# Will this change to a Trainium2 kernel pass its check?

The kernel runs 3 model parts in a row (fastc, vitl, phimoe) on the 8 cores of one Trainium2 chip. It is written with Tile and Bass and kept as a source tree under src/, which a build step joins into one file. The check builds it, runs it in the instruction-level simulator with the race detector on, and compares the outputs with a reference. The source before the change passes.

## The change

~~~diff
--- a/src/common/consts.py
+++ b/src/common/consts.py
@@ -26,7 +26,7 @@
         self.ones = ctx.fixed("ones", [P, 512])
         nc.vector.memset(self.ones, 1.0)
         self.identity32 = ctx.fixed("identity32", [P, P], F32)
-        nc.vector.tensor_copy(self.identity32, self.identity)
+        nc.scalar.copy(self.identity32, self.identity)
         self.zeros = ctx.fixed("zeros", [P, 512])
         nc.gpsimd.memset(self.zeros, 0.0)
         self.last_of_65 = ctx.fixed("last_of_65", [P, 65])
--- a/src/common/context.py
+++ b/src/common/context.py
@@ -33,6 +33,8 @@
             self.tc.no_sync_barrier()
         for step in work:
             step()
+    def pin(self, ins):
+        return self.tc.keep_in_program_order(ins)
     def free(self, *tiles):
         self.arena.free(*tiles)
 
--- a/src/common/matmul.py
+++ b/src/common/matmul.py
@@ -6,7 +6,7 @@
     return last
 def transpose(ctx, out, in_):
     rows = in_.shape[0]
-    ctx.nc.tensor.transpose(out, in_, ctx.consts.identity[0:rows, 0:rows])
+    return ctx.nc.tensor.transpose(out, in_, ctx.consts.identity[0:rows, 0:rows])
 def columns(ctx, name, rows, count):
     from_psum = ctx.ps(name + "_t", [P, count], BF16)
     transpose(ctx, from_psum, rows)
--- a/src/common/vectors.py
+++ b/src/common/vectors.py
@@ -37,9 +37,9 @@
         self.turned = True
         ctx, nc = self.ctx, self.ctx.nc
         ps = ctx.ps("vector_cols", [P, P], BF16)
-        transpose(ctx, ps, self.raw)
+        ctx.pin(transpose(ctx, ps, self.raw))
         self.narrow, self.wide = ctx.fixed("columns_bf", [P, self.count]), ctx.fixed("columns", [P, self.count], F32)
-        nc.vector.tensor_copy(self.wide, ps[:, 0:self.count])
+        ctx.pin(nc.vector.tensor_copy(self.wide, ps[:, 0:self.count]))
         nc.vector.tensor_copy(self.narrow, ps[:, 0:self.count])
         ctx.free(ps, self.raw)
         self.cols = {k: self.wide[:, lo:lo + n] for k, (lo, n) in self.where.items()}
--- a/src/fastc/attention.py
+++ b/src/fastc/attention.py
@@ -2,14 +2,14 @@
 from src.common.matmul import keep_warm
 from src.common.softmax import Attention, Block, heads
 from src.fastc.config import A, B, E, EXTRA, FIRST_A, HEADS, N, PAD
-from src.fastc.qkv import BY_RECEIVER, arrived, paired_weights, send
+from src.fastc.qkv import BY_RECEIVER, arrived, send
 from src.fastc.stages import add_product, normed
 def receive_mix(ctx):
     ga, gb = ctx.sb("got_a", [E, HEADS, A + 2 * PAD]), ctx.sb("got_b", [E, HEADS, B + 2 * PAD])
     ctx.exchange.prepare(ga[:, :, :], gb[:, :, :])
     return ga, gb
 def send_qkv(ctx, state, parts):
-    pairs, sources = paired_weights(ctx), []
+    pairs, sources = ctx.keep["qk_pairs"], []
     for part in parts:
         h = normed(ctx, state, part, "a")
         sources += send(ctx, state, h, pairs, A if part.first else B)
--- a/src/fastc/ffn.py
+++ b/src/fastc/ffn.py
@@ -24,5 +24,6 @@
             ctx.stream.done(*(f"{which}up{i}" for i in range(HID // UP)))
         add_product(ctx, part, [hid[:, m, :] for m in range(HID // P)], down, state.rows[f"b_{which}down"], 0.5)
         ctx.free(h, hid)
+        ctx.gap("fastc " + which, pinned=False)
     ctx.stream.done(*(f"{which}down{i}" for i in range(HID // DOWN)))
 
--- a/src/fastc/layer.py
+++ b/src/fastc/layer.py
@@ -32,7 +32,6 @@
 def run(ctx, state, parts):
     received = Received(ctx)
     ffn(ctx, state, parts, "f1")
-    ctx.gap("fastc ffn", pinned=False)
     attention(ctx, state, parts, received)
     ctx.gap("fastc conv")
     convolution(ctx, state, parts)
--- a/src/fastc/qkv.py
+++ b/src/fastc/qkv.py
@@ -8,12 +8,11 @@
         self.tiles = [ctx.sb(f"got_{k}{n}", [p, HEADS, n]) for n in (A, B) for k, p in (("qk", P), ("v", E))]
         ctx.exchange.prepare(*(t[:, :, :] for t in self.tiles))
 def paired_weights(ctx):
-    out = ctx.sb("qk_pairs", [P, KD, HEADS, P])
+    out = ctx.keep["qk_pairs"] = ctx.sb("qk_pairs", [P, KD, HEADS, P])
     for i, name in enumerate(("fq", "fk")):
         w = ctx.stream.get(name)
-        ctx.nc.vector.tensor_copy(out[:, :, :, i * E:(i + 1) * E], w[:, :, :].rearrange("p t (h e) -> p t h e", e=E))
+        ctx.pin(ctx.nc.vector.tensor_copy(out[:, :, :, i * E:(i + 1) * E], w[:, :, :].rearrange("p t (h e) -> p t h e", e=E)))
     ctx.stream.done("fq", "fk")
-    return out
 def send(ctx, state, h, pairs, rows):
     nc, v = ctx.nc, ctx.stream.get("fv")
     ones, out = ctx.consts.ones[:, 0:rows], []
--- a/src/schedule.py
+++ b/src/schedule.py
@@ -1,5 +1,5 @@
 from src.common.consts import Consts
-from src.fastc import layer as fastc, plan as fastc_plan, prepare as fastc_prepare
+from src.fastc import layer as fastc, plan as fastc_plan, prepare as fastc_prepare, qkv as fastc_qkv
 from src.phimoe import layer as phimoe, plan as phimoe_plan, prepare as phimoe_prepare
 from src.vitl import attention as vitl_attention, layer as vitl, plan as vitl_plan, prepare as vitl_prepare
 GATES = ["fo", "vo0", "vup7"]
@@ -25,7 +25,7 @@
         keep["every"] = vitl_attention.receive_rows(ctx)
     def before_phimoe():
         keep["keys"] = phimoe_prepare.turned_keys(ctx)
-    ctx.fill["fastc ffn"] = [lambda: state.more_taps(ctx)]
+    ctx.fill["fastc f1"] = [state.rest.turn, lambda: fastc_qkv.paired_weights(ctx), lambda: state.more_taps(ctx)]
     ctx.fill["fastc qkv"] = [lambda: state.more_tables(ctx)]
     ctx.fill["fastc mix"] = [before_vitl]
     def publish_y0():
~~~

## Review

The diff moves the weight pairing, the vector turn and the tap work into a fill keyed "fastc f1" and adds a method pin next to gap. The first question is how gap runs its fill and what pinned=False does in src/common/context.py.

~~~text
$ cat -n src/common/context.py | sed -n '1,60p'
1	from dataclasses import dataclass, field
2	from concourse import mybir
3	BF16, F32 = mybir.dt.bfloat16, mybir.dt.float32
4	ACT = mybir.ActivationFunctionType
5	ALU = mybir.AluOpType
6	AXIS = mybir.AxisListType
7	P = 128
8	CORES = 8
9	@dataclass
10	class Ctx:
11	    tc: object
12	    ins: dict
13	    outs: list
14	    arena: object
15	    small: object
16	    stream: object = None
17	    exchange: object = None
18	    consts: object = None
19	    keep: dict = field(default_factory=dict)
20	    fill: dict = field(default_factory=dict)
21	    @property
22	    def nc(self):
23	        return self.tc.nc
24	    def sb(self, name, shape, dtype=BF16):
25	        return self.arena.sb(name, shape, dtype)
26	    def fixed(self, name, shape, dtype=BF16):
27	        return self.arena.sb(name, shape, dtype, space="fixed")
28	    def ps(self, name, shape, dtype=F32):
29	        return self.arena.ps(name, shape, dtype)
30	    def gap(self, name, pinned=True):
31	        work = self.fill.pop(name, [])
32	        if work and pinned:
33	            self.tc.no_sync_barrier()
34	        for step in work:
35	            step()
36	    def free(self, *tiles):
37	        self.arena.free(*tiles)
~~~

Lines 30 to 35 of src/common/context.py answer it: gap pops its list, so the fill runs once, after the first part, and pinned=False omits no_sync_barrier. The diff changes src/schedule.py; which calls come before and after the fill there?

~~~text
$ cat -n src/schedule.py | sed -n '1,60p'
1	from src.common.consts import Consts
2	from src.fastc import layer as fastc, plan as fastc_plan, prepare as fastc_prepare
3	from src.phimoe import layer as phimoe, plan as phimoe_plan, prepare as phimoe_prepare
4	from src.vitl import attention as vitl_attention, layer as vitl, plan as vitl_plan, prepare as vitl_prepare
5	GATES = ["fo", "vo0", "vup7"]
6	def run(ctx):
7	    pid = ctx.nc.sync.partition_id()
8	    x = fastc_prepare.load_x(ctx, pid)
9	    state, keep = fastc.State(ctx), ctx.keep
10	    ctx.consts = Consts(ctx)
11	    vitl_loads = vitl_plan.loads(ctx.ins, phimoe_plan.early(ctx.ins))
12	    ctx.stream.add([*fastc_plan.loads(ctx.ins), *vitl_loads, *phimoe_plan.loads(ctx.ins)])
13	    ctx.consts.load_edges(ctx, pid)
14	    keep["vitl_vectors"], keep["phimoe_vectors"] = vitl_prepare.vectors(ctx), phimoe_prepare.vectors(ctx)
15	    ctx.nc.gpsimd.keepalive_nop([ctx.nc.gpsimd.lower_ap(ctx.stream.get("f1down1"))])
16	    state.loads(ctx)
17	    keep["vitl_vectors"].load()
18	    keep["phimoe_vectors"].load()
19	    keep["rope_rows"] = phimoe_prepare.rope_rows(ctx)
20	    def before_vitl():
21	        keep["vitl_vectors"].turn()
22	        keep["phimoe_vectors"].turn()
23	        keep["folded"] = vitl_prepare.fold(ctx, keep["vitl_vectors"])
24	    def receive_rows():
25	        keep["every"] = vitl_attention.receive_rows(ctx)
26	    def before_phimoe():
27	        keep["keys"] = phimoe_prepare.turned_keys(ctx)
28	    ctx.fill["fastc ffn"] = [lambda: state.more_taps(ctx)]
29	    ctx.fill["fastc qkv"] = [lambda: state.more_tables(ctx)]
30	    ctx.fill["fastc mix"] = [before_vitl]
31	    def publish_y0():
32	        keep["y0"].append(fastc.result(ctx, state, x[1]))
33	        with ctx.exchange.behind(keep["every"][:, :, :, :]):
34	            fastc.publish(ctx, keep["y0"])
35	    ctx.fill["vitl rows"] = [before_phimoe, publish_y0, lambda: state.free(ctx)]
36	    ctx.fill["fastc conv"] = [receive_rows]
37	    fastc.run(ctx, state, x)
38	    keep["y0"] = [fastc.result(ctx, state, x[0])]
39	    ends, y1 = vitl.run(ctx, keep["y0"][0])
40	    def publish_y1():
41	        with ctx.exchange.behind(ends[:, :, :]):
42	            vitl.publish(ctx, y1)
43	    ctx.fill["phimoe qkv"] = [publish_y1]
44	    phimoe.run(ctx, ends)
~~~

src/schedule.py lines 6 to 37 show the fill registered before fastc.run, and state.more_taps as the old fill; uses of state.rest are not shown there. The diff turns state.rest through src/common/vectors.py: what does turn touch, and is it idempotent?

~~~text
$ cat -n src/common/vectors.py | sed -n '1,60p'
1	import math
2	from src.common.context import BF16, F32, P
3	from src.common.matmul import transpose
4	from src.common.stream import load
5	class Vectors:
6	    def __init__(self, ctx, tag, columns, rows):
7	        nc, self.ctx = ctx.nc, ctx
8	        raw = self.raw = ctx.fixed("vector_rows", [P, P])
9	        nc.vector.memset(raw, 0.0)
10	        at, self.where, moves = 0, {}, []
11	        for name, n, parts in columns:
12	            moves += [(raw[at:at + n, span], view) for span, view in parts]
13	            self.where[name] = (at, n)
14	            at += n
15	        self.count, self.turned = at, False
16	        self.loads = [(tag + "_columns", raw, moves)]
17	        self.line, self.rows, at, moves = None, {}, 0, []
18	        if rows:
19	            sizes = [sum(math.prod(v.shape) for v in views) for _, views in rows]
20	            self.line = ctx.fixed("row_vectors", [P, sum(sizes)])
21	            nc.gpsimd.memset(self.line, 0.0)
22	            for (name, views), n in zip(rows, sizes):
23	                self.rows[name], row = self.line[:, at:at + n], self.line[0:1, at:at + n]
24	                if len(views) == 1:
25	                    moves.append((row, views[0].unsqueeze(0)))
26	                else:
27	                    steps = row.rearrange("o (h i e) -> o i h e", i=len(views), e=views[0].shape[1])
28	                    moves += [(steps[:, i], v.unsqueeze(0)) for i, v in enumerate(views)]
29	                at += n
30	            self.loads.append((tag + "_rows", self.line, moves))
31	    def load(self):
32	        for name, tile, moves in self.loads:
33	            load(self.ctx.tc, self.ctx.nc.gpsimd, name, tile, moves)
34	    def turn(self):
35	        if self.turned:
36	            return
37	        self.turned = True
38	        ctx, nc = self.ctx, self.ctx.nc
39	        ps = ctx.ps("vector_cols", [P, P], BF16)
40	        transpose(ctx, ps, self.raw)
41	        self.narrow, self.wide = ctx.fixed("columns_bf", [P, self.count]), ctx.fixed("columns", [P, self.count], F32)
42	        nc.vector.tensor_copy(self.wide, ps[:, 0:self.count])
43	        nc.vector.tensor_copy(self.narrow, ps[:, 0:self.count])
44	        ctx.free(ps, self.raw)
45	        self.cols = {k: self.wide[:, lo:lo + n] for k, (lo, n) in self.where.items()}
46	        self.bf = {k: self.narrow[:, lo:lo + n] for k, (lo, n) in self.where.items()}
47	    def free(self):
48	        self.ctx.free(self.narrow, self.wide, *([self.line] if self.line is not None else []))
~~~

The schedule lines left the owner of state.rest open. The diff names ctx.stream.get and ctx.stream.done in qkv.py and ffn.py; which places in src call the stream, turn, rest, more_taps or pin-like ordering functions?

~~~text
$ grep -rnE 'stream\.(get|done|add)|\.rest\b|\.turn\b|\.turn\(|more_taps|keep_in_program_order|no_sync_barrier|def get|def done' src
src/vitl/attention.py:63:        w = [ctx.stream.get(f"vo{r // 4}")[:, r % 4, at] for r in range(CORES)]
src/vitl/attention.py:67:    ctx.stream.done("vo0", "vo1")
src/vitl/ffn.py:6:    nc, get, cols = ctx.nc, ctx.stream.get, vectors.cols
src/vitl/ffn.py:25:            ctx.stream.done(f"vup{m // per}")
src/vitl/ffn.py:34:            ctx.stream.done(f"vdown{m // per}")
src/vitl/prepare.py:12:    nc, w, g = ctx.nc, ctx.stream.get("vqkv"), vectors.cols["g_a"]
src/vitl/prepare.py:28:    ctx.stream.done("vqkv")
src/schedule.py:12:    ctx.stream.add([*fastc_plan.loads(ctx.ins), *vitl_loads, *phimoe_plan.loads(ctx.ins)])
src/schedule.py:15:    ctx.nc.gpsimd.keepalive_nop([ctx.nc.gpsimd.lower_ap(ctx.stream.get("f1down1"))])
src/schedule.py:21:        keep["vitl_vectors"].turn()
src/schedule.py:22:        keep["phimoe_vectors"].turn()
src/schedule.py:28:    ctx.fill["fastc ffn"] = [lambda: state.more_taps(ctx)]
src/common/stream.py:39:    def get(self, name):
src/common/stream.py:42:    def done(self, *names):
src/common/context.py:33:            self.tc.no_sync_barrier()
src/common/softmax.py:26:        self.ctx, self.scale, self.turn = ctx, scale, 0
src/common/softmax.py:34:        self.turn += 1
src/common/softmax.py:35:        return self.first[self.turn % 2]
src/common/softmax.py:83:            ctx.tc.keep_in_program_order(ctx.nc.scalar.preload_act_table_set("natural_log_exp_and_others"))
src/phimoe/layer.py:8:    nc, w = ctx.nc, ctx.stream.get("po")
src/phimoe/layer.py:18:    ctx.stream.done("po")
src/phimoe/project.py:21:    nc, wq, wkv = ctx.nc, ctx.stream.get("pq"), ctx.stream.get("pkv")
src/phimoe/project.py:25:    ctx.stream.done("pq", "pkv")
src/phimoe/attention.py:39:    nc, v = ctx.nc, ctx.stream.get("pv")
src/phimoe/attention.py:46:    ctx.stream.done("pv")
src/phimoe/prepare.py:17:    nc, k = ctx.nc, ctx.stream.get("pk")
src/phimoe/prepare.py:25:    ctx.stream.done("pk")
src/fastc/layer.py:13:        self.rest = vectors(ctx)
src/fastc/layer.py:15:        self.rest.load()
src/fastc/layer.py:18:        self.rows = self.first.rows | self.rest.rows
src/fastc/layer.py:20:        for v in self.first, self.rest:
src/fastc/layer.py:22:                v.turn()
src/fastc/layer.py:26:    def more_taps(self, ctx):
src/fastc/layer.py:31:        self.rest.free()
src/fastc/conv.py:9:    nc, w, rows, halves = ctx.nc, ctx.stream.get("pw1"), h.shape[2], []
src/fastc/conv.py:50:    ctx.stream.done("pw1")
src/fastc/conv.py:52:    w = ctx.stream.get("pw2")
src/fastc/conv.py:58:    ctx.stream.done("pw2")
src/fastc/attention.py:17:    ctx.stream.done("fv")
src/fastc/attention.py:51:    o = ctx.stream.get("fo")
(48 lines in all)
~~~

vectors.py lines 34 to 48: turn is guarded by self.turned, transposes on the tensor engine, copies on vector and frees raw. stream.get and done are defined in stream.py lines 39 and 42. How does the stream place and issue weight loads, and what does get or done trigger?

~~~text
$ cat -n src/common/stream.py | sed -n '1,60p'
1	from src.common.context import BF16
2	SLOTS = 8
3	DONE = 16
4	class Load:
5	    def __init__(self, name, *parts, shape=None):
6	        self.name = name
7	        self.parts = parts if shape else [(slice(None), parts[0])]
8	        self.shape = shape or parts[0].shape
9	def load(tc, queue, name, tile, parts):
10	    sem = tc.alloc_semaphore(name)
11	    with tc.tile_critical(name=name, done={(sem, DONE * len(parts)): [tile]}):
12	        for dst, src in parts:
13	            queue.dma_start(out=dst, in_=src).then_inc(sem, DONE)
14	class Stream:
15	    def __init__(self, tc, arena, queue, gates):
16	        self.tc, self.arena, self.queue, self.todo, self.tiles, self.issued = tc, arena, queue, [], {}, 0
17	        self.gates = list(gates)
18	        self.sems = [tc.alloc_semaphore(f"stream{i}") for i in range(SLOTS)]
19	    def add(self, loads):
20	        self.todo += loads
21	        self.pump()
22	    def pump(self):
23	        while self.todo and self.todo[0].name not in self.gates:
24	            load = self.todo[0]
25	            tile = self.arena.sb(load.name, load.shape, BF16, space="ring", must=False)
26	            if tile is None:
27	                return
28	            self.todo.pop(0)
29	            sem = self.sems[self.issued % SLOTS]
30	            self.issued += 1
31	            with self.tc.tile_critical(name=load.name, done={(sem, DONE * len(load.parts)): [tile]}):
32	                for at, view in load.parts:
33	                    self.queue.dma_start(out=tile[at], in_=view).then_inc(sem, DONE)
34	            self.tiles[load.name] = tile
35	    def pass_gate(self, arrived):
36	        self.gates.pop(0)
37	        self.queue.keepalive_nop([self.queue.lower_ap(arrived)])
38	        self.pump()
39	    def get(self, name):
40	        assert name in self.tiles, f"{name} is not loaded yet; next is {self.todo[0].name if self.todo else None}"
41	        return self.tiles[name]
42	    def done(self, *names):
43	        for n in names:
44	            self.arena.free(self.tiles.pop(n))
45	        self.pump()
~~~

The grep put self.rest in src/fastc/layer.py at lines 13 to 31 and an automatic turn at line 22. In which place do first and rest turn, how is more_taps built, and what follows the ffn call in run?

~~~text
$ cat -n src/fastc/layer.py | sed -n '1,60p'
1	from src.common.context import ALU, BF16, CORES, P
2	from src.common.norm import normalize
3	from src.fastc.attention import attention
4	from src.fastc.config import A, B, D, EPS, FIRST_A
5	from src.fastc.conv import convolution
6	from src.fastc.ffn import ffn
7	from src.fastc.qkv import Received
8	from src.fastc.prepare import first_vectors, output_affine, rope_raw, rope_table, tap_matrices, vectors
9	class State:
10	    def __init__(self, ctx):
11	        self.first = first_vectors(ctx)
12	        self.first.load()
13	        self.rest = vectors(ctx)
14	    def loads(self, ctx):
15	        self.rest.load()
16	        self.raw = rope_raw(ctx, "cos"), rope_raw(ctx, "sin")
17	        self.g_out, self.b_out = output_affine(ctx)
18	        self.rows = self.first.rows | self.rest.rows
19	    def col(self, name):
20	        for v in self.first, self.rest:
21	            if name in v.where:
22	                v.turn()
23	                return v.cols[name]
24	    def more_tables(self, ctx):
25	        self.tables = rope_table(ctx, "cos", self.raw[0], False), rope_table(ctx, "sin", self.raw[1], True)
26	    def more_taps(self, ctx):
27	        self.taps = tap_matrices(ctx, self.col("taps"))
28	    def free(self, ctx):
29	        ctx.free(self.g_out, self.b_out)
30	        self.first.free()
31	        self.rest.free()
32	def run(ctx, state, parts):
33	    received = Received(ctx)
34	    ffn(ctx, state, parts, "f1")
35	    ctx.gap("fastc ffn", pinned=False)
36	    attention(ctx, state, parts, received)
37	    ctx.gap("fastc conv")
38	    convolution(ctx, state, parts)
39	    ffn(ctx, state, parts, "f2")
40	    return parts
41	def result(ctx, state, part):
42	    nc, rows = ctx.nc, part.rows
43	    n, y = ctx.sb("n", [rows, D]), ctx.sb("y0", [rows, D])
44	    normalize(ctx, n, part.x, EPS)
45	    nc.vector.tensor_tensor(n, n, state.g_out[0:rows, :], ALU.mult)
46	    nc.vector.tensor_tensor(y, n, state.b_out[0:rows, :], ALU.add)
47	    ctx.free(n, part.x)
48	    return y
49	def publish(ctx, ys):
50	    nc = ctx.nc
51	    ya, yb = (nc.dram_tensor(name, [CORES * n, D], BF16) for name, n in (("y0_a", A), ("y0_b", B)))
52	    ctx.exchange.prepare(ya[:, :], yb[:, :], stream="outputs")
53	    ctx.exchange.gather((ys[0][:, :], "R p f -> S (R p) f"), (ys[1][:, :], "R p f -> S (R p) f"))
54	    nc.sync.dma_start(out=ctx.outs[0][FIRST_A:, :], in_=ya[:, :])
55	    nc.sync.dma_start(out=ctx.outs[0][0:FIRST_A, :], in_=yb[:, :])
56	    ctx.free(ys[1])
~~~

stream.py shows eight reused semaphores and a pump at every done; layer.py line 22 turns either vector set on first use. Open hazards: an early get of fq or fk, slot reuse by earlier pumps, fill order, and a blocked queue. From the ffn.py hunk, which weights are freed before the new gap?

~~~text
$ cat -n src/fastc/ffn.py | sed -n '1,40p'
1	from src.common.context import ACT, P
2	from src.common.matmul import accumulate
3	from src.fastc.config import HID, KD
4	from src.fastc.stages import add_product, normed
5	UP, DOWN = 1024, 1024
6	def hidden(ctx, state, h, which):
7	    nc, rows = ctx.nc, h.shape[2]
8	    hid = ctx.sb("hid", [P, HID // P, rows])
9	    bias, per = state.col(f"b_{which}up"), UP // P
10	    for m in range(HID // P):
11	        w = ctx.stream.get(f"{which}up{m // per}")
12	        ps = ctx.ps("pre", [P, rows])
13	        accumulate(nc, ps, [(w[:, k, m % per * P:(m % per + 1) * P], h[:, k, :]) for k in range(KD)])
14	        nc.scalar.activation(hid[:, m, :], ps, ACT.Silu, bias=bias[:, m:m + 1])
15	        ctx.free(ps)
16	    return hid
17	def ffn(ctx, state, parts, which):
18	    per = DOWN // P
19	    down = [ctx.stream.get(f"{which}down{m // per}")[:, m % per, :] for m in range(HID // P)]
20	    for part in parts:
21	        h = normed(ctx, state, part, which)
22	        hid = hidden(ctx, state, h, which)
23	        if not part.first:
24	            ctx.stream.done(*(f"{which}up{i}" for i in range(HID // UP)))
25	        add_product(ctx, part, [hid[:, m, :] for m in range(HID // P)], down, state.rows[f"b_{which}down"], 0.5)
26	        ctx.free(h, hid)
27	    ctx.stream.done(*(f"{which}down{i}" for i in range(HID // DOWN)))
~~~

The stream loads whatever fastc_plan.loads returns, per schedule.py line 12, and frees into an arena space named ring. Which loads precede fq and fk, in which order, and how large is the ring?

~~~text
$ grep -rnE 'Load\(|^def loads|^def early|^(UP|DOWN|HID|KD|D|E|HEADS|A|B)\b.*=|ring|RING|Stream\(|Arena\(|GATES|pass_gate|def (free|sb|ps|_place|place)' src
src/main.py:16:        arena = Arena(tc, stack, ring=106 * KB, fixed=22 * KB, work=60 * KB)
src/main.py:20:        ctx.stream = Stream(tc, arena, tc.nc.sync, schedule.GATES)
src/vitl/config.py:1:D, KD, HID, HEADS, E = 1024, 8, 4096, 16, 64
src/vitl/plan.py:6:def loads(ins, between):
src/vitl/plan.py:9:    out = [Load("vqkv", *parts, shape=[P, KD, 3, MINE])]
src/vitl/plan.py:11:    out += [Load(f"vo{i}", tiled(w["o"][i * D // 2:(i + 1) * D // 2, :])) for i in range(2)]
src/vitl/plan.py:12:    out += [Load(f"vup{i}", tiled(w["up"][:, i * UP_BLOCK:(i + 1) * UP_BLOCK])) for i in range(HID // UP_BLOCK)]
src/vitl/plan.py:13:    return out + [Load(f"vdown{i}", tiled(w["down"][i * DOWN_BLOCK:(i + 1) * DOWN_BLOCK, :])) for i in range(HID // DOWN_BLOCK)]
src/vitl/attention.py:44:    ctx.stream.pass_gate(every[:, :, :, :])
src/schedule.py:5:GATES = ["fo", "vo0", "vup7"]
src/common/arena.py:70:    def sb(self, name, shape, dtype=mybir.dt.bfloat16, space="work", must=True):
src/common/arena.py:80:    def ps(self, name, shape, dtype=mybir.dt.float32):
src/common/arena.py:88:    def free(self, *tiles):
src/common/stream.py:25:            tile = self.arena.sb(load.name, load.shape, BF16, space="ring", must=False)
src/common/stream.py:35:    def pass_gate(self, arrived):
src/common/vectors.py:47:    def free(self):
src/common/context.py:24:    def sb(self, name, shape, dtype=BF16):
src/common/context.py:28:    def ps(self, name, shape, dtype=F32):
src/common/context.py:36:    def free(self, *tiles):
src/common/softmax.py:3:E = 64
src/phimoe/config.py:1:D, KD, E = 2048, 16, 128
src/phimoe/plan.py:7:def early(ins):
src/phimoe/plan.py:8:    return [Load("pk", _cache(ins["phimoe_k_past"]))]
src/phimoe/plan.py:9:def loads(ins):
src/phimoe/plan.py:12:    return [Load("pq", tiled(w["w_q"])), Load("pkv", *kv, shape=[P, 16, 2, P]),
src/phimoe/plan.py:13:            Load("pv", _cache(w["v_past"])), Load("po", tiled(w["w_o"]))]
src/build.py:6:module's names by string (globals(), getattr on a module), assignments to another module's names.
src/build.py:181:    def place(name):
src/fastc/config.py:1:D, KD, HID, HEADS, E = 512, 4, 2048, 8, 64
src/fastc/config.py:3:A, B, PAD, TAPS = 128, 32, 4, 9
src/fastc/layer.py:28:    def free(self, ctx):
src/fastc/plan.py:9:    loads = [Load(f"{which}up{i}", tiled(up, i * UP, (i + 1) * UP)) for i in range(HID // UP)]
src/fastc/plan.py:10:    return loads + [Load(f"{which}down{i}", tiled(down[i * DOWN:(i + 1) * DOWN, :])) for i in range(HID // DOWN)]
src/fastc/plan.py:11:def loads(ins):
src/fastc/plan.py:13:    out = [*ffn(ins, "f1"), Load("fq", tiled(w["q"])), Load("fk", tiled(w["k"])), Load("fv", tiled(w["v"]))]
src/fastc/plan.py:14:    out += [Load("fo", w["o"][:, :].rearrange("(h e) n -> e h n", e=E)), Load("pw1", tiled(w["pw1"])), Load("pw2", tiled(w["pw2"]))]
src/fastc/attention.py:24:    ctx.stream.pass_gate(gb[:, :, :])
src/fastc/attention.py:38:    ctx.stream.pass_gate(received.tiles[3][:, :, :])
src/fastc/ffn.py:5:UP, DOWN = 1024, 1024
~~~

ffn.py lines 23 to 27: up weights are freed only by the part without first, so an early fill frees fq and fk before them; plan.py lines 13 to 14 put gated fo after fv, so that pump would stop. main.py line 16 gives a 106 KB ring and 60 KB work. How does src/common/arena.py place and free a tile?

~~~text
$ cat -n src/common/arena.py | sed -n '1,80p'
1	from concourse import bass, mybir
2	BANK = 2048
3	BANKS = 8
4	BIG = 4096
5	SIZE = {mybir.dt.bfloat16: 2, mybir.dt.float32: 4}
6	class Space:
7	    def __init__(self, lo, hi, big=None):
8	        self.clock, self.free, self.big = 0, [(lo, hi, 0)], big
9	    def _gaps(self):
10	        out = []
11	        for lo, hi, _ in self.free:
12	            if out and out[-1][1] == lo:
13	                out[-1][1] = hi
14	            else:
15	                out.append([lo, hi])
16	        return out
17	    def _oldest(self, n):
18	        best = None
19	        for i in range(len(self.free)):
20	            end, age = self.free[i][0], 0
21	            for lo, hi, freed in self.free[i:]:
22	                if lo != end:
23	                    break
24	                end, age = hi, max(age, freed)
25	                if end - self.free[i][0] >= n:
26	                    if best is None or age < best[0]:
27	                        best = (age, self.free[i][0])
28	                    break
29	        return best and best[1]
30	    def take(self, n):
31	        if self.big and n >= self.big:
32	            start = max((hi - n for lo, hi in self._gaps() if hi - lo >= n), default=None)
33	        else:
34	            start = self._oldest(n)
35	        if start is None:
36	            return None
37	        stop, kept = start + n, []
38	        for lo, hi, freed in self.free:
39	            if hi <= start or lo >= stop:
40	                kept.append((lo, hi, freed))
41	                continue
42	            if lo < start:
43	                kept.append((lo, start, freed))
44	            if hi > stop:
45	                kept.append((stop, hi, freed))
46	        self.free = sorted(kept)
47	        return start
48	    def give(self, lo, n):
49	        self.clock += 1
50	        self.free = sorted([*self.free, (lo, lo + n, self.clock)])
51	    def room(self):
52	        return sum(hi - lo for lo, hi, _ in self.free)
53	class Arena:
54	    def __init__(self, tc, stack, **sizes):
55	        self.tc, self.live, self.count = tc, {}, 0
56	        self.sbuf = stack.enter_context(tc.tile_pool(name="arena", bufs=1))
57	        self.psum = stack.enter_context(tc.tile_pool(name="banks", bufs=1, space=bass.MemoryType.PSUM))
58	        self.spaces, at = {"psum": Space(0, BANKS)}, 0
59	        for name, size in sizes.items():
60	            self.spaces[name] = Space(at, at + size, BIG if name == "work" else None)
61	            at += size
62	    def _name(self, name):
63	        self.count += 1
64	        return f"{name}_{self.count}"
65	    def _bytes(self, shape, dtype):
66	        n = SIZE[dtype]
67	        for d in shape[1:]:
68	            n *= d
69	        return n
70	    def sb(self, name, shape, dtype=mybir.dt.bfloat16, space="work", must=True):
71	        n = -(-self._bytes(shape, dtype) // 32) * 32
72	        at = self.spaces[space].take(n)
73	        if at is None:
74	            assert not must, f"no room for {name} {shape}: {self.spaces[space].room()} bytes free in pieces {self.spaces[space].free}"
75	            return None
76	        name = self._name(name)
77	        tile = self.sbuf.tile(list(shape), dtype, name=name, tag=name, offset=at)
78	        self.live[id(tile)] = (space, at, n, tile)
79	        return tile
80	    def ps(self, name, shape, dtype=mybir.dt.float32):
~~~

The pin of context.py calls tc.keep_in_program_order, whose effect no printed line shows. Where does lib/concourse define or use keep_in_program_order?

~~~text
$ grep -rnE 'keep_in_program_order|def no_sync_barrier|program_order' lib/concourse
(library or docs, not printed)
~~~

arena.py lines 17 to 49 show age-based placement, so freeing fq and fk earlier changes which ring bytes later loads take; no overlap of live tiles follows from take. The grep pointed to lib/concourse/tile.py line 1674 for keep_in_program_order. Does it order a pinned instruction across engines or only among pinned ones?

~~~text
$ cat -n lib/concourse/tile.py | sed -n '1660,1725p'
(library or docs, not printed)
~~~

The docstring at tile.py lines 1675 to 1683 says a pin adds a NoSync edge to the same engine's previous instruction in this block, an edge that points backward. Open from arena.py: work room and release of qk_pairs. What sizes and frees does src/fastc give?

~~~text
$ grep -rnE 'ctx\.(sb|fixed|free|gap)\(|stream\.done|^def ' src/fastc
src/fastc/stages.py:11:def normed(ctx, state, part, which):
src/fastc/stages.py:12:    n = ctx.sb("n", [part.rows, D])
src/fastc/stages.py:15:    h = ctx.sb("h", [P, KD, part.rows])
src/fastc/stages.py:17:    ctx.free(ps, n)
src/fastc/stages.py:19:def add_product(ctx, part, acts, weights, bias, scale=1.0):
src/fastc/stages.py:21:    ones, new = ctx.consts.ones[:, 0:rows], ctx.sb("x", [rows, D], F32)
src/fastc/stages.py:30:        y = ctx.sb("yt", [P, KD, rows], F32)
src/fastc/stages.py:34:        ctx.free(flipped, y)
src/fastc/stages.py:36:    ctx.free(ps, part.x)
src/fastc/config.py:14:def shards():
src/fastc/layer.py:29:        ctx.free(self.g_out, self.b_out)
src/fastc/layer.py:32:def run(ctx, state, parts):
src/fastc/layer.py:35:    ctx.gap("fastc ffn", pinned=False)
src/fastc/layer.py:37:    ctx.gap("fastc conv")
src/fastc/layer.py:41:def result(ctx, state, part):
src/fastc/layer.py:43:    n, y = ctx.sb("n", [rows, D]), ctx.sb("y0", [rows, D])
src/fastc/layer.py:47:    ctx.free(n, part.x)
src/fastc/layer.py:49:def publish(ctx, ys):
src/fastc/layer.py:56:    ctx.free(ys[1])
src/fastc/plan.py:5:def tiled(w, lo=None, hi=None):
src/fastc/plan.py:7:def ffn(ins, which):
src/fastc/plan.py:11:def loads(ins):
src/fastc/conv.py:8:def gated(ctx, bias, h, u, pieces):
src/fastc/conv.py:17:    sig = ctx.sb("sig", [P, KD, rows])
src/fastc/conv.py:25:    ctx.free(gate, value, sig)
src/fastc/conv.py:26:def filtered(ctx, taps, u, first, rows):
src/fastc/conv.py:31:def norm_silu(ctx, conv, gain, bias):
src/fastc/conv.py:33:    rounded, n = ctx.sb("rounded", [P, KD, rows]), ctx.sb("n", [rows, D])
src/fastc/conv.py:39:    back, out = turned(ctx, [(n, rows)], KD), ctx.sb("u2", [P, KD, rows])
src/fastc/conv.py:42:    ctx.free(rounded, n, ps, back, conv)
src/fastc/conv.py:44:def convolution(ctx, state, parts):
src/fastc/conv.py:45:    taps, u = state.taps, ctx.sb("u", [P, KD, WIDE])
src/fastc/conv.py:49:        ctx.free(h)
src/fastc/conv.py:50:    ctx.stream.done("pw1")
src/fastc/conv.py:57:        ctx.free(u2)
src/fastc/conv.py:58:    ctx.stream.done("pw2")
src/fastc/conv.py:59:    ctx.free(u, taps)
src/fastc/attention.py:7:def receive_mix(ctx):
src/fastc/attention.py:8:    ga, gb = ctx.sb("got_a", [E, HEADS, A + 2 * PAD]), ctx.sb("got_b", [E, HEADS, B + 2 * PAD])
src/fastc/attention.py:11:def send_qkv(ctx, state, parts):
(92 lines in all)
~~~

The last lines showed neither the size of taps nor the free of qk_pairs; the output stopped before both. They showed small temporaries n, h and x. Room in work and later ring fragmentation stay open. The run is to answer whether either refuses the kernel, or whether an order edge blocks.

## Verdict

1. The change moves rest.turn, the fq/fk pairing and more_taps into part one's end in ffn, calls ctx.pin at three places (the transpose and one copy in Vectors.turn, the copy in the pairing loop), and moves identity32's copy to the scalar engine.
2. Fill: context.py:31 pops the list, so the second part does not repeat it. vectors.py:35 guards a second turn; layer.py:22 finds it turned.
3. Weights: stream.py:23-34 issues fq, fk and fv until the gate fo (schedule.py:5, plan.py:13-14). The early done reaches that gate and issues nothing, so the order of loads and their semaphore slots stay the same there.
4. Ring: arena.py:17-49 removes taken ranges, so live tiles do not share bytes. Ages of freed ranges change, so later loads may lie elsewhere; a lack of room there that lasts until the load is asked for would show as a failed get. Sizes of later loads were not read: open, weighed as unlikely.
5. Order: tile.py:1674-1704 adds only a backward NoSync edge on one engine, within the block, if an earlier instruction of that engine stands there. No cycle is seen; the loads of fq and fk come from the sync queue and do not depend on the vector engine in the lines read. The other producers were not all read.
6. Work: qk_pairs takes 4*8*128*2 = 8192 bytes of 60 KB through part two's ffn. The size of taps and the free of qk_pairs were not read. This is the heaviest risk and stays open; it likely fits, since part two is small.
7. The copy of identity32 is a tile read and write, likely ordered by Tile.

Forecast: passes.

## The check

~~~text
tile_stack_fastc_vitl_phimoe.py: 33 modules, 1320 lines
Relative error of output 0 in the simulator: 4.599e-03
Relative error of output 1 in the simulator: 5.232e-03
Relative error of output 2 in the simulator: 6.088e-03
1 passed
~~~

## What the pass rests on

The run passed with relative errors of 4.599e-03, 5.232e-03 and 6.088e-03, so neither open risk refuses the kernel; it does not show why. The gap of ffn.py now runs once for each part. Does the kernel survive if context.py line 31 leaves the list in place?

The pop in src/common/context.py line 31 guards the count of fills: the changed ffn calls the gap "fastc f1" after each part, and the list may run only after the first. Its first run frees fq and fk through stream.done, which removes them from Stream.tiles (stream.py line 44). With get instead of pop, the second call should enter paired_weights again, and stream.get("fq") should meet its assert at stream.py line 40 while the kernel is being traced, before any core runs.

~~~diff
--- a/src/common/context.py
+++ b/src/common/context.py
@@ -28,7 +28,7 @@
     def ps(self, name, shape, dtype=F32):
         return self.arena.ps(name, shape, dtype)
     def gap(self, name, pinned=True):
-        work = self.fill.pop(name, [])
+        work = self.fill.get(name, [])
         if work and pinned:
             self.tc.no_sync_barrier()
         for step in work:
~~~

Likely refused at the build with an AssertionError: fq is not loaded yet; next is fo. It should be raised from paired_weights on the second call of the gap "fastc f1", after the second part of the ffn.

~~~text
tile_stack_fastc_vitl_phimoe.py: 33 modules, 1320 lines
src/main.py:22: in tile_stack_fastc_vitl_phimoe_kernel
src/schedule.py:37: in schedule__run
src/fastc/layer.py:34: in fastc_layer__run
src/fastc/ffn.py:27: in fastc_ffn__ffn
src/common/context.py:35: in gap
src/schedule.py:28: in <lambda>
src/fastc/qkv.py:13: in fastc_qkv__paired_weights
src/common/stream.py:40: in get
E   AssertionError: fq is not loaded yet; next is fo
1 failed
~~~

## Why

The changed ffn in src/fastc/ffn.py calls the gap "fastc f1" after each part, and the pop in src/common/context.py line 31 lets its list run once. That run builds qk_pairs and takes fq and fk out of Stream.tiles through stream.done. With get in place of pop, the build stopped in Stream.get, called by paired_weights, with "fq is not loaded yet; next is fo"; with pop, the kernel passed. The runs do not isolate the pins, the changed ages of ring ranges, the work space that qk_pairs takes during the second part, or the scalar copy of identity32.

In these sources fills that free stream tiles held while gap popped its list; the fill of "fastc f1" failed when its list stayed for a second call of the gap.

Read before the verdict: src/common/context.py:1-60, src/schedule.py:1-60, src/common/vectors.py:1-60, src/common/stream.py:1-60, src/fastc/layer.py:1-60, src/fastc/ffn.py:1-40, src/common/arena.py:1-80, lib/concourse/tile.py:1660-1725.
